# Will this change to a Trainium2 kernel pass its check?

The kernel runs 3 model parts in a row (persimmon, moonl, qwen317) on the 8 cores of one Trainium2 chip. It is written with Tile and Bass and kept as a source tree under src/, which a build step joins into one file. The check builds it, runs it in the instruction-level simulator with the race detector on, and compares the outputs with a reference. The source before the change passes.

## The change

~~~diff
--- a/src/common/exchange.py
+++ b/src/common/exchange.py
@@ -36,27 +36,35 @@
         for lo, hi, tile in chunks:
             last = ex.gather(tile[:], own[:, lo * n : hi * n])
     return chunks, last
-def to_rank0(ctx, stream, slot, mine, whole, behind=None, then=lambda: None):
+def to_rank0(ctx, stream, pieces, whole, behind=None, then=lambda: None):
     tc = ctx.tc
     with tc.collective(replica_groups=GROUP, shared_outs=[whole], sems=1, stream=stream) as cc:
         (got,) = cc.sems
         for arm in tc.SwitchCoreId([mybir.EngineType.Pool], n=128):
-            rank = arm.logical % CORES
+            rank, sent = arm.logical % CORES, []
             if rank:
                 peer = get_cc_xor_peer_info(arm.logical, rank)
-                send = cc.remote_dma(slot(rank), mine, remote_sem=got, pid=peer.peer_pid, routing_id=peer.peer_routing_id,
-                                     dma_engine_mask=peer.peer_dma_mask)
+                for slot, mine in pieces:
+                    sent.append(cc.remote_dma(slot(rank), mine, remote_sem=got, pid=peer.peer_pid, routing_id=peer.peer_routing_id,
+                                              dma_engine_mask=peer.peer_dma_mask))
             else:
                 total = sum(bin(get_cc_xor_peer_info(arm.logical + r, r).peer_dma_mask).count("1") for r in range(1, CORES))
                 cc.wait_entry_barrier(synchronizes=[whole])
-                send = ctx.nc.gpsimd.dma_start(out=slot(0), in_=mine)
-                cc.wait_inc(got, total, acquire=[whole])
+                for slot, mine in pieces:
+                    sent.append(ctx.nc.gpsimd.dma_start(out=slot(0), in_=mine))
+                cc.wait_inc(got, total * len(pieces), acquire=[whole])
                 then()
-            if behind is not None:
+            for send in sent if behind is not None else ():
                 order.after(ctx, send, behind, "others have the DMA engines")
-def publish(ctx, n, mine, tiles, behind):
-    whole = ctx.nc.dram_tensor(f"whole_{n}", [tiles, CORES, OWN, mine.shape[-1]], BF)
+def publish(ctx, name, n, y, blocks, behind=None):
+    count = sum(hi - lo for lo, hi in blocks)
+    whole, at, pieces, stores = ctx.nc.dram_tensor(f"whole_{name}", [count, CORES, OWN, y.shape[-1]], BF), 0, [], []
+    for lo, hi in blocks:
+        part = whole[at : at + hi - lo]
+        one = hi - lo == 1
+        pieces.append((lambda rank, part=part, one=one: part[0, rank] if one else part[:, rank], y[OWN * lo : OWN * hi, :]))
+        stores.append((ctx.outs[n][128 * lo : 128 * hi, :], part.rearrange("i r j f -> (i r j) f")))
+        at += hi - lo
     flat = whole[:, :, :, :].rearrange("i r j f -> (i r j) f")
-    to_rank0(ctx, f"publish_{n}", lambda rank: whole[:, rank, :, :], mine, flat, behind,
-             lambda: ctx.nc.gpsimd.dma_start(out=ctx.outs[n][:, :], in_=flat))
+    to_rank0(ctx, f"publish_{name}", pieces, flat, behind, lambda: [ctx.nc.gpsimd.dma_start(out=out, in_=in_) for out, in_ in stores])
 
--- a/src/common/places.py
+++ b/src/common/places.py
@@ -38,18 +38,17 @@
     "m_qT": (2, A + 10), "m_rot": (1.5, A + 12), "m_t1": (3, A + 13.5), "m_t2": (3, W + 121.5), "m_rotT": (1, W + 124.5),
     "m_qL": (5.75, A + 32), "m_p": (1.25, A + 56, A + 57.25, A + 58.5), "m_pT": (2, A + 18, A + 20), "m_mixL": (5.75, A + 24),
     "m_mixT": (2, A + 30), "m_one": (1 / 32, *(A + 55 + i / 32 for i in range(16))), "m_sq": (1, A + 38),
-    "m_x3": (6, A + 32), "m_n3": (3, A + 39), "m_h3": (2, A + 42), "m_h3_all": (7.5, W + 88.5, W + 91, W + 96),
-    "m_hid": (5, A + 44), "m_th": (1.25, A + 10, A + 11.25), "m_gate": (1.25, A + 12.5, A + 13.75),
-    "m_part": (3, A + 55, A + 58), "m_arrived": (3, A, A + 3, A + 6, A + 16, A + 19), "m_y1": (3, W + 116),
+    "m_x3": (6, A + 32), "m_n3": (3, A + 39), "m_h3": (1.5, A + 42), "m_h3_first": (0.5, A + 43.5), "m_h3_all_first": (3, W + 88.5), "m_h3_all": (6, W + 91.5, W + 97.5),
+    "m_hid": (4, A + 44), "m_hid_first": (1, A + 48), "m_th": (2, A + 8, A + 10), "m_gate": (2, A + 12, A + 14),
+    "m_part": (3, A + 55, A + 58, W + 103.5), "m_arrived": (3, A, A + 3, A + 16, A + 19, A + 39), "m_y1": (3, W + 116),
 }
 QWEN = {
     "k_past": (4, A + 10, W + 106.5, W + 84, W + 110.5), "v_past": (16, W),
     "q_kT": (8, W + 16, A + 24), "q_w_qkv": (16, W + 60), "q_w_o": (8, W + 76),
-    "q_sums": (1 / 32, A + 61), "q_sq": (1, A + 22.5), "q_n": (4, W + 119), "q_hT_own": (0.5, W + 123), "q_hT": (4, W + 24),
-    "q_h": (4, W + 31), "q_part": (1, W + 35), "q_arrived": (8, W + 36), "q_y2": (1, W + 44), "q_one": (0.125, W + 45),
-    "q_qk": (1, W + 45.125), "q_u": (1, W + 46.125), "q_t": (1, W + 47.125), "q_sq2": (1, W + 48.125), "q_qkv": (0.75, W + 49.125),
-    "q_qm": (1, W + 50), "q_p": (1, W + 51), "q_pT": (1, W + 52), "q_dot": (0.5, W + 53), "q_fresh": (0.0625, W + 53.5),
-    "q_mix": (0.125, W + 53.625),
+    "q_sums": (1 / 32, A + 61), "q_sq": (1, A + 22.5), "q_n": (4, W + 119), "q_hT_own": (0.5, W + 123), "q_hT": _const(4000, 4096),
+    "q_h": (4, W + 123.5), "q_arrived": (8, W + 106.5), "q_part": (1, A + 49), "q_y2": (1, A + 50), "q_one": (0.125, A + 61.25),
+    "q_qk": (1, A + 6), "q_u": (1, A + 7), "q_t": (1, A + 38), "q_sq2": (1, W + 84), "q_qkv": (0.75, W + 85), "q_qm": (1, W + 86),
+    "q_p": (1, W + 87), "q_pT": (1, W + 114.5), "q_dot": (0.5, W + 115.5), "q_fresh": (0.0625, A + 61.5), "q_mix": (0.125, A + 61.625),
 }
 PLACES = CONST | PERSIMMON | MOONL | QWEN
 
--- a/src/moonl/down.py
+++ b/src/moonl/down.py
@@ -1,51 +1,40 @@
 from src.common.arena import Banks
 from src.common.exchange import Exchange
 from src.common.pipeline import Pipeline
-from src.common.types import ALU, BF, ENGINES, F32, OWN, P
+from src.common.types import ALU, BF, F32, OWN, P
 from src.moonl import config as c
-ORDER = (4, 0, 1, 2, 3)
-def tile(ctx, plan, i, pipe, ring):
-    nc, part, banks = ctx.nc, ctx.tile("m_part", [P, c.WIDTH], BF), [ring.next([P, 512], F32) for _ in range(c.WIDTH // 512)]
-    with pipe.section() as s:
+FIRST = c.TILES - 1
+def begin(ctx, plan):
+    plan.arrived = {i: ctx.tile("m_arrived", [P, c.WIDTH], BF) for i in range(c.TILES)}
+    plan.y, plan.parts = ctx.tile("m_y1", [c.MY_TOKENS, c.WIDTH], BF), {}
+    plan.down, plan.down_ring, plan.sums = Pipeline(ctx, "m_down"), Banks(ctx, "m_down", range(4)), Banks(ctx, "m_sum", [6])
+def tile(ctx, plan, i):
+    nc, part = ctx.nc, ctx.tile("m_part", [P, c.WIDTH], BF)
+    banks = [plan.down_ring.next([P, 512], F32) for _ in range(c.WIDTH // 512)]
+    with plan.down.section() as s:
         for a, y in enumerate(banks):
             cols = slice(512 * a, 512 * a + 512)
             for k in range(c.HT):
-                last = nc.tensor.matmul(y[:], plan.hid[:, k, i].rearrange("p r j -> p (r j)"), plan.w_down[:, k, cols],
-                                        start=k == 0, stop=k == c.HT - 1)
+                hid = plan.hid_first[:, k, :] if i == FIRST else plan.hid[:, k, i].rearrange("p r j -> p (r j)")
+                last = nc.tensor.matmul(y[:], hid, plan.w_down[:, k, cols], start=k == 0, stop=k == c.HT - 1)
             engine = ("act", "dve")[(a + i) % 2]
             s.wait(engine, "full", s.add("full", last))
             s.add(engine, nc.scalar.mul(part[:, cols], y[:], 0.5) if engine == "act" else nc.vector.tensor_scalar_mul(part[:, cols], y[:], 0.5))
-        s.finish([plan.hid, plan.w_down], "full")
+        s.finish([plan.hid_first if i == FIRST else plan.hid, plan.w_down], "full")
         s.finish([part, *banks], "act", "dve")
-    return part
-def collect(ctx, plan, tiles, ring, done=None):
+    plan.parts[i] = part
+def send(ctx, plan, stream, tiles):
+    with Exchange(ctx, [plan.arrived[i][:] for i in tiles], stream) as ex:
+        for i in tiles:
+            ex.scatter(plan.arrived[i][:], plan.parts[i][:], "R (S j) f -> S (R j) f", j=OWN)
+def collect(ctx, plan, tiles, done=lambda a: None):
     n = c.MY_TOKENS
     lo, hi = OWN * min(tiles), OWN * (max(tiles) + 1)
     for a in range(0, c.WIDTH, 512):
-        y = ring.next([n, 512], F32)
+        y = plan.sums.next([n, 512], F32)
         for t, i in enumerate(tiles):
             ctx.nc.tensor.matmul(y[:], ctx.const.pick_i[:, i, :n], plan.arrived[i][:, a : a + 512], start=t == 0,
                                  stop=t == len(tiles) - 1)
         ctx.nc.vector.tensor_tensor(plan.y[lo:hi, a : a + 512], y[lo:hi, :], plan.x3[lo:hi, a : a + 512], ALU.add)
-        if done:
-            done(a // 512)
-def run(ctx, plan, squares, normed, send):
-    plan.arrived = {i: ctx.tile("m_arrived", [P, c.WIDTH], BF) for i in ORDER}
-    plan.y = ctx.tile("m_y1", [c.MY_TOKENS, c.WIDTH], BF)
-    pipe, ring, sums = Pipeline(ctx, "m_down"), Banks(ctx, "m_down", range(6)), Banks(ctx, "m_sum", [6, 7])
-    def scatter(ex, i, part):
-        ex.scatter(plan.arrived[i][:], part[:], "R (S j) f -> S (R j) f", j=OWN)
-    first, *rest = ORDER
-    with ctx.tc.manual_schedule(engines=ENGINES):
-        with Exchange(ctx, [plan.arrived[first][:]], "m_first") as ex:
-            scatter(ex, first, tile(ctx, plan, first, pipe, ring))
-        parts = [tile(ctx, plan, rest[0], pipe, ring)]
-        collect(ctx, plan, [first], sums, squares)
-        normed()
-        parts.append(tile(ctx, plan, rest[1], pipe, ring))
-        send()
-        with Exchange(ctx, [plan.arrived[i][:] for i in rest], "m_down") as ex:
-            for n, i in enumerate(rest):
-                scatter(ex, i, parts[n] if n < 2 else tile(ctx, plan, i, pipe, ring))
-    return lambda: collect(ctx, plan, rest, sums)
+        done(a // 512)
 
--- a/src/moonl/oproj.py
+++ b/src/moonl/oproj.py
@@ -1,10 +1,9 @@
-from src.common import norms, turn
+from src.common import evac, exchange, norms, turn
 from src.common.arena import Banks
-from src.common.exchange import gather_chunks
 from src.common.pipeline import Pipeline
-from src.common.types import ACT, AX, BF, F32, P
+from src.common.types import ACT, AX, BF, CORES, F32, OWN, P
 from src.moonl import config as c
-CHUNKS = (2, 4, 6)
+STEP = 6
 def project(ctx, plan):
     nc, n, one = ctx.nc, c.MY_TOKENS, ctx.tile("m_one", [P, 8], F32)
     ring = Banks(ctx, "m_x3", [4, 5, 6])
@@ -32,7 +31,17 @@
         nc.vector.tensor_scalar_mul(rows[:, 512 * k : 512 * k + 512], y[:], one[:n, 4:5])
     for k, y in enumerate(ys):
         nc.scalar.copy(plan.x3[:, 512 * k : 512 * k + 512], y[:])
-    own = ctx.tile("m_h3", [P, c.KT * n], BF)
-    turn.with_gain(ctx, Banks(ctx, "m_turn3", [0, 1]), rows, lambda k: own[:, k * n : k * n + n], "moonl_g_m", step=2)
-    plan.hg, plan.hg_arrived = gather_chunks(ctx, "m_norm", "m_h3_all", own, n, CHUNKS)
+    turn_and_share(ctx, plan, rows)
+def turn_and_share(ctx, plan, rows):
+    n, rest = c.MY_TOKENS, c.MY_TOKENS - OWN
+    first, own = ctx.tile("m_h3_first", [P, c.KT, OWN], BF), ctx.tile("m_h3", [P, c.KT, rest], BF)
+    ring = Banks(ctx, "m_turn3", [0, 1])
+    for k in range(0, c.KT, STEP):
+        ps = ring.next([P, STEP, n], BF)
+        turn.blocks(ctx, ps, rows, k, STEP, c.KT)
+        evac.copy(ctx, first[:, k : k + STEP, :], ps[:, :, rest:], on="act")
+        evac.copy(ctx, own[:, k : k + STEP, :], ps[:, :, :rest], on="dve")
+    plan.hg_first = ctx.tile("m_h3_all_first", [P, CORES, c.KT * OWN], BF)
+    exchange.gather(ctx, "m_first_norm", plan.hg_first[:], first[:].rearrange("p k t -> p (k t)"))
+    plan.hg, plan.hg_arrived = exchange.gather_chunks(ctx, "m_norm", "m_h3_all", own[:].rearrange("p k t -> p (k t)"), rest, (STEP, STEP))
 
--- a/src/moonl/up.py
+++ b/src/moonl/up.py
@@ -2,49 +2,55 @@
 from src.common.pipeline import Pipeline
 from src.common.types import ACT, ALU, BF, CORES, F32, OWN, P
 from src.moonl import config as c
-RING, SLOTS = 6, 2
-def run(ctx, plan):
-    nc, n = ctx.nc, c.MY_TOKENS
-    plan.hid = ctx.tile("m_hid", [P, c.HT, c.TILES, CORES, OWN], BF)
-    ring = Banks(ctx, "m_gu", range(2, 2 + RING))
-    banks = [ring.next([P, 4, n], F32) for _ in range(RING)]
-    ths, gates = ([ctx.tile(name, [P, 4, n], F32) for _ in range(SLOTS)] for name in ("m_th", "m_gate"))
-    with Pipeline(ctx, "m_up", ("full", "act", "mid", "dve")).section() as s:
-        begun = 0
-        for m in range(c.HT):
-            ys = {}
-            for half in range(2):
-                for part in range(2):
-                    s.wait("tensor", "dve", (begun - RING) // 2 + 1)
-                    ys[half, part] = banks[begun % RING]
-                    begun += 1
-            step = 1 if m == 0 else len(plan.hg)
-            for first in range(0, len(plan.hg), step):
-                for (half, part), y in ys.items():
-                    for lo, hi, h in plan.hg[first : first + step]:
-                        h4 = h[:].rearrange("p r (k t) -> p r k t", t=n)
-                        for k in range(lo, hi):
-                            last = nc.tensor.matmul(y[:], plan.w_gu[:, part, k, 128 * m : 128 * m + 128],
-                                                    h4[:, 4 * half : 4 * half + 4, k - lo, :], start=k == 0, stop=k == c.KT - 1)
-                    if hi == c.KT:
-                        full = s.add("full", last)
-                        _finish(ctx, plan, s, m, half, part, y, full, ths, gates)
+REST = c.TILES - 1
+def gain(ctx, plan):
+    for k in range(c.KT):
+        w = plan.w_gu[:, :, k, :]
+        ctx.nc.vector.tensor_scalar_mul(w, w, ctx.const.col("moonl_g_m", k))
+def begin(ctx, plan):
+    plan.pipe, plan.ring = Pipeline(ctx, "m_up", ("full", "act", "mid", "dve")), Banks(ctx, "m_gu", range(4))
+    plan.hid_first = ctx.tile("m_hid_first", [P, c.HT, P], BF)
+    plan.hid = ctx.tile("m_hid", [P, c.HT, REST, CORES, OWN], BF)
+def _finish(ctx, s, full, gate, up, out):
+    nc = ctx.nc
+    th, g = ctx.tile("m_th", [P, 512], F32), ctx.tile("m_gate", [P, 512], F32)
+    s.wait("act", "full", full[0])
+    s.wait("dve", "act", s.add("act", nc.scalar.activation(th[:], gate[:], ACT.Tanh, scale=0.5)))
+    s.wait("dve", "full", full[1])
+    mid = s.add("mid", nc.vector.scalar_tensor_tensor(g[:], th[:], 1.0, gate[:], ALU.add, ALU.mult))
+    s.wait("dve", "mid", mid)
+    in0, in1 = (t.rearrange("p (r i j) -> p r i j", r=CORES, j=OWN) for t in (g[:], up[:])) if len(out.shape) == 4 else (g[:], up[:])
+    s.add("dve", nc.vector.tensor_tensor(out, in0, in1, ALU.mult))
+    s.finish([th], "act", "dve")
+    s.finish([g], "mid", "dve")
+def first(ctx, plan):
+    nc, n = ctx.nc, OWN
+    banks = [plan.ring.next([P, 512], F32) for _ in range(2)]
+    h = plan.hg_first[:].rearrange("p r (k t) -> p r k t", t=n)
+    with plan.pipe.section() as s:
+        full = []
+        for part, y in enumerate(banks):
+            for m in range(c.HT):
+                for k in range(c.KT):
+                    last = nc.tensor.matmul(y[:, 128 * m : 128 * m + 128], plan.w_gu[:, part, k, 128 * m : 128 * m + 128], h[:, :, k, :],
+                                            start=k == 0, stop=k == c.KT - 1)
+            full.append(s.add("full", last))
+        _finish(ctx, s, full, *banks, plan.hid_first[:].rearrange("p m t -> p (m t)"))
+        s.finish([plan.w_gu, plan.hg_first], "full")
+        s.finish([plan.hid_first, *banks], "dve")
+def columns(ctx, plan, m):
+    nc, n = ctx.nc, REST * OWN
+    banks = [plan.ring.next([P, 512], F32) for _ in range(2)]
+    with plan.pipe.section() as s:
+        full = []
+        for part, y in enumerate(banks):
+            for lo, hi, h in plan.hg:
+                h4 = h[:].rearrange("p r (k t) -> p r k t", t=n)
+                for k in range(lo, hi):
+                    last = nc.tensor.matmul(y[:], plan.w_gu[:, part, k, 128 * m : 128 * m + 128], h4[:, :, k - lo, :],
+                                            start=k == 0, stop=k == c.KT - 1)
+            full.append(s.add("full", last))
+        _finish(ctx, s, full, *banks, plan.hid[:, m].rearrange("p i r j -> p r i j"))
         s.finish([plan.w_gu, *(h for _, _, h in plan.hg)], "full")
-        s.finish([plan.hid, *banks, *ths, *gates], "dve")
-def _finish(ctx, plan, s, m, half, part, y, full, ths, gates):
-    nc, pair = ctx.nc, s.count["dve"]
-    th, gate = ths[pair % SLOTS], gates[pair % SLOTS]
-    if part == 0:
-        s.wait("act", "full", full)
-        s.wait("act", "dve", pair - SLOTS + 1)
-        s.wait("dve", "act", s.add("act", nc.scalar.activation(th[:], y[:], ACT.Tanh, scale=0.5)))
-        s.add("mid", nc.vector.scalar_tensor_tensor(gate[:], th[:], 1.0, y[:], ALU.add, ALU.mult))
-        return
-    out = plan.hid[:, m, :, 4 * half : 4 * half + 4, :].rearrange("p i r j -> p r i j")
-    g4, u4 = (t.rearrange("p r (i j) -> p r i j", j=OWN) for t in (gate[:], y[:]))
-    s.wait("dve", "full", full)
-    s.wait("dve", "mid", s.count["mid"])
-    for a in range(4):
-        last = nc.vector.tensor_tensor(out[:, a], g4[:, a], u4[:, a], ALU.mult)
-    s.add("dve", last)
+        s.finish([plan.hid, *banks], "dve")
 
--- a/src/qwen317/attention.py
+++ b/src/qwen317/attention.py
@@ -4,7 +4,7 @@
 from src.qwen317 import config as c
 def scores(ctx, plan):
     nc, one = ctx.nc, plan.one
-    ps = Banks(ctx, "q_qT", [5]).next([P, c.ROWS], BF)
+    ps = Banks(ctx, "q_qT", [4]).next([P, c.ROWS], BF)
     nc.tensor.transpose(ps[:], plan.qkv[:, 0, :], ctx.const.ident[:])
     qm = ctx.tile("q_qm", [P, c.BATCH, c.PAIR], BF)
     nc.vector.tensor_tensor(qm[:], ps[:, : c.PAIR].unsqueeze(1).broadcast_to([P, c.BATCH, c.PAIR]), plan.of_batch[:], ALU.mult)
@@ -30,7 +30,7 @@
     nc.vector.tensor_scalar(plan.fresh[:], plan.own_row[:], one[:, 16:17], one[:, 18:19], ALU.mult, ALU.mult)
 def mix(ctx, plan):
     nc = ctx.nc
-    ps, pT = Banks(ctx, "q_pT", [7]).next([P, c.ST, c.ROWS], BF), ctx.tile("q_pT", [P, c.ST, c.ROWS], BF)
+    ps, pT = Banks(ctx, "q_pT", [4]).next([P, c.ST, c.ROWS], BF), ctx.tile("q_pT", [P, c.ST, c.ROWS], BF)
     for k in range(c.ST):
         nc.tensor.transpose(ps[:, k, :], plan.p[:, 128 * k : 128 * k + 128], ctx.const.ident[:])
     evac.copy(ctx, pT[:], ps[:])
@@ -44,8 +44,4 @@
     plan.mix = ctx.tile("q_mix", [P, 3 * c.BATCH], BF)
     nc.gpsimd.memset(plan.mix[:, c.PAIR :], 0.0)
     evac.copy(ctx, plan.mix[:, : c.PAIR], out[:].rearrange("p d b -> p (d b)"))
-def run(ctx, plan):
-    s = scores(ctx, plan)
-    softmax(ctx, plan, s)
-    mix(ctx, plan)
 
--- a/src/qwen317/heads.py
+++ b/src/qwen317/heads.py
@@ -3,7 +3,7 @@
 from src.common.types import ACT, ALU, BF, F32
 from src.qwen317 import config as c
 def project(ctx, plan):
-    ps = Banks(ctx, "q_qkv", [4]).next([c.ROWS, 4, c.HEAD], F32)
+    ps = Banks(ctx, "q_qkv", [5]).next([c.ROWS, 4, c.HEAD], F32)
     for k in range(c.KT):
         ctx.nc.tensor.matmul(ps[:], plan.h[:, k, :], plan.w_qkv[:, k, :], start=k == 0, stop=k == c.KT - 1)
     return ps
--- a/src/qwen317/out.py
+++ b/src/qwen317/out.py
@@ -4,12 +4,12 @@
 from src.qwen317 import config as c
 from src.qwen317.take import OWN
 def begin(ctx, plan, y1):
-    plan.part_ps, plan.parts = Banks(ctx, "q_o", [3]).next([P, 512], F32), ctx.tile("q_arrived", [P, CORES, 512], BF)
+    plan.part_ps, plan.parts = Banks(ctx, "q_o", [7]).next([P, 512], F32), ctx.tile("q_arrived", [P, CORES, 512], BF)
     ctx.nc.gpsimd.memset(plan.parts[:], 0.0)
     for a in range(4):
         lo = 512 * a % c.BEFORE
         ctx.nc.tensor.matmul(plan.part_ps[32 * a : 32 * a + 32, :], plan.source[OWN, :], y1[OWN, lo : lo + 512], start=True, stop=False)
-def run(ctx, plan):
+def send(ctx, plan):
     nc, ps = ctx.nc, plan.part_ps
     for d in range(2):
         for a in range(4):
@@ -17,8 +17,10 @@
                              start=False, stop=d == 1)
     part = ctx.tile("q_part", [P, 512], BF)
     nc.scalar.copy(part[:], ps[:])
-    exchange.to_rank0(ctx, "out", lambda r: plan.parts[:, r, :], part[:], plan.parts[:])
-    y = Banks(ctx, "q_y2", [0]).next([P, 512], F32)
+    exchange.to_rank0(ctx, "out", [(lambda r: plan.parts[:, r, :], part[:])], plan.parts[:])
+def store(ctx, plan):
+    nc = ctx.nc
+    y = Banks(ctx, "q_y2", [4]).next([P, 512], F32)
     for r in range(CORES):
         nc.tensor.matmul(y[:], ctx.const.ident[:], plan.parts[:, r, :], start=r == 0, stop=r == CORES - 1)
     y2 = ctx.tile("q_y2", [P, 512], BF)
--- a/src/qwen317/take.py
+++ b/src/qwen317/take.py
@@ -18,7 +18,7 @@
     nc.vector.tensor_copy(n[OWN, c.BEFORE :], n[OWN, : c.WIDTH - c.BEFORE])
 def send(ctx, plan):
     nc = ctx.nc
-    spread, ps = plan.n[OWN, :].rearrange("t (p k) -> t k p", k=c.KT), Banks(ctx, "q_hT", [7]).next([P, c.KT, c.BATCH], BF)
+    spread, ps = plan.n[OWN, :].rearrange("t (p k) -> t k p", k=c.KT), Banks(ctx, "q_hT", [4]).next([P, c.KT, c.BATCH], BF)
     for k in range(c.KT):
         nc.tensor.transpose(ps[:, k, :], spread[:, k, :], ctx.const.ident[OWN, OWN])
     own, plan.hT = ctx.tile("q_hT_own", [P, c.KT * c.BATCH], BF), ctx.tile("q_hT", [P, CORES, c.KT * c.BATCH], BF)
--- a/src/schedule.py
+++ b/src/schedule.py
@@ -1,7 +1,7 @@
 from src.common import exchange
 from src.common.arena import Banks
+from src.common.types import ENGINES
 from src.moonl import attention as m_attention
-from src.moonl import config as m
 from src.moonl import down as m_down
 from src.moonl import latent
 from src.moonl import loads as m_loads
@@ -68,39 +68,56 @@
     m_attention.run(ctx, plan)
     m_attention.lift(ctx, plan)
     ctx.stage()
+    m_up.gain(ctx, plan)
     m_oproj.run(ctx, plan)
     ctx.stage()
-    ring = Banks(ctx, "kT", [2, 3])
+    ring = Banks(ctx, "kT", [4, 5])
     for quarter in (0, 1):
         q_loads.turn_keys(ctx, after, quarter, keys[quarter], ring)
     ctx.stage()
     q_loads.gain(ctx, after)
     ctx.stream.hold(plan.hg_arrived)
     q_loads.values(ctx, after)
-    m_up.run(ctx, plan)
-    exchange.publish(ctx, 0, plan.y0[:], p.TILES, plan.hg_arrived)
-    ctx.stage()
-    ctx.const.log_and_exp(ctx)
-    finish = m_down.run(ctx, plan, lambda a: take.squares(ctx, after, plan.y, a), lambda: take.normed(ctx, after, plan.y),
-                        lambda: take.send(ctx, after))
-    ctx.stage()
-    def rest():
-        for quarter in (2, 3):
-            q_loads.turn_keys(ctx, after, quarter, keys[quarter], ring)
-        out.begin(ctx, after, plan.y)
-        finish()
-    return rest
-def qwen(ctx, before, plan, rest_before):
-    take.copies(ctx, plan)
-    ps = q_heads.project(ctx, plan)
-    rest_before()
-    q_heads.norm_and_turn(ctx, plan, ps)
-    exchange.publish(ctx, 1, before.y[:], m.TILES, plan.arrived)
-    q_attention.run(ctx, plan)
-    out.run(ctx, plan)
+    return lambda: [q_loads.turn_keys(ctx, after, quarter, keys[quarter], ring) for quarter in (2, 3)]
+def moonl_mlp_and_qwen(ctx, before, plan, turn_keys):
+    m_up.begin(ctx, before)
+    m_down.begin(ctx, before)
+    with ctx.tc.manual_schedule(engines=ENGINES):
+        m_up.first(ctx, before)
+        m_down.tile(ctx, before, m_down.FIRST)
+        m_down.send(ctx, before, "m_first", (m_down.FIRST,))
+        m_up.columns(ctx, before, 0)
+        m_down.collect(ctx, before, (m_down.FIRST,), lambda a: take.squares(ctx, plan, before.y, a))
+        ctx.const.log_and_exp(ctx)
+        take.normed(ctx, plan, before.y)
+        turn_keys()
+        take.send(ctx, plan)
+        m_up.columns(ctx, before, 1)
+        take.copies(ctx, plan)
+        ps = q_heads.project(ctx, plan)
+        m_up.columns(ctx, before, 2)
+        q_heads.norm_and_turn(ctx, plan, ps)
+        s = q_attention.scores(ctx, plan)
+        out.begin(ctx, plan, before.y)
+        m_up.columns(ctx, before, 3)
+        q_attention.softmax(ctx, plan, s)
+        m_down.tile(ctx, before, 0)
+        q_attention.mix(ctx, plan)
+        m_down.tile(ctx, before, 1)
+        out.send(ctx, plan)
+        m_down.send(ctx, before, "m_down", (0, 1))
+        m_down.tile(ctx, before, 2)
+        m_down.tile(ctx, before, 3)
+        m_down.send(ctx, before, "m_down_2", (2, 3))
+        m_down.collect(ctx, before, (0, 1))
+        out.store(ctx, plan)
+        m_down.collect(ctx, before, (2, 3))
+    exchange.publish(ctx, "1_a", 1, before.y, [(0, 2), (4, 5)])
+    exchange.publish(ctx, "1_b", 1, before.y, [(2, 4)])
 def run(ctx):
     first, second = Persimmon(), Moonl()
     finish, third = persimmon(ctx, first, second)
-    rest = moonl(ctx, second, third, finish)
-    qwen(ctx, second, third, rest)
+    turn_keys = moonl(ctx, second, third, finish)
+    exchange.publish(ctx, "0", 0, second.y0, [(0, p.TILES)], second.hg_arrived)
+    moonl_mlp_and_qwen(ctx, second, third, turn_keys)
 
~~~

## Review

The change moves many arena places and splits the Moonlight MLP in two parts. This read asks where each place in src/common/places.py lies before the change, names such as m_h3, m_hid and m_arrived among them.

~~~text
$ cat -n src/common/places.py | sed -n '1,70p'
1	SBUF_KB = 207.5
2	W, A = 16.5, 145.0
3	def _const(byte, size):
4	    return (size / 1024, byte / 1024)
5	CONST = {
6	    "ident": _const(0, 256), "mask": _const(256, 256), "ones": _const(512, 256), "pick": _const(768, 32),
7	    "vec": _const(800, 480), "eps": (32 / 1024, 1280 / 1024, 1312 / 1024), "own16": _const(1344, 32), "own": _const(1376, 192),
8	    "source": _const(9248, 64), "vec_rows": _const(1632, 256), "vec_raw": _const(1888, 256), "pick_i": _const(2848, 1152),
9	    "stats": (160 / 1024, *((2144 + 160 * i) / 1024 for i in range(4))),
10	    "rows": _const(4000, 4096),
11	    "x_own": _const(8096, 4096),
12	    "q_raw": _const(8096, 1024), "own_row": _const(9120, 64), "head": _const(9184, 32), "head_block": _const(9216, 32),
13	    "table": _const(12192, 3072), "swing": _const(15264, 1536),
14	    "m_turn_k": _const(12192, 512), "m_turn_q": _const(12704, 512), "m_cs": _const(13216, 256),
15	    "q_table": _const(13472, 2048), "of_batch": _const(15520, 1024),
16	}
17	PERSIMMON = {
18	    "w_qkv_in": (24, W + 24), "w_qkv": (24, W),
19	    "w_o": (16, *(W + 24 + 16 * a for a in range(4))),
20	    "w_up": (16, *(W + 88.5 + 16 * m for m in range(2))),
21	    "w_down": (8, W, W + 8, W + 16, W + 120.5),
22	    "h": (24, A), "b_qkv": (1.5, A + 59.5), "bias": (1.5, W + 124.5), "moments": (1 / 32, A + 56.5), "first_moments": (1 / 32, A + 56.625), "all_moments": (1 / 4, A + 56.75), "x_mine": (4, A + 47), "b_col": (1, A + 57),
23	    "x": (4, *(W + 88.5 + 4 * i for i in range(6))), "n1": (4, *(W + 112.5 + 4 * i for i in range(3))),
24	    "qT": (6, A + 24), "kT": (3, A + 30), "v": (3, A + 33), "sq": (2, A + 36), "qn": (2, A + 38, A + 40), "turned": (1, A + 42, A + 43),
25	    "tmp": (2, A + 44), "p": (1.5, A + 47, A + 48.5, A + 50), "pT": (1.5, A + 51.5, A + 53, A + 54.5),
26	    "one": (1 / 32, *(A + 56 + i / 32 for i in range(16))), "mix_out": (3, A + 56.5), "mix_in": (3, A + 59.5),
27	    "cs": (0.5, A + 46), "gains": (0.5, A + 46.5),
28	    "x1": (8, A + 24), "n2": (4, A + 32), "h2": (3, A + 36), "h2_all": (9, A, A + 3, A + 9, A + 15),
29	    "hid": (12, A + 39), "relu": (1.5, A + 51, A + 52.5, A + 54), "y0": (4, A + 51),
30	    "part": (6, A + 56, A + 32), "arrived": (6, *(A + 6 * a for a in range(4))),
31	}
32	MOONL = {
33	    "m_w_q": (54, W + 24), "m_w_kv": (10.5, W + 78),
34	    "m_w_lift": (18, W + 88.5), "m_w_kT": (9, W + 106.5),
35	    "m_w_o": (12, W, W + 12, A + 39),
36	    "m_w_gu": (24, W + 24), "m_w_down": (12, W + 48),
37	    "m_n1": (3, W + 115.5), "m_h": (2, W + 118.5), "m_lat_own": (1, W + 120.5), "m_lat": (5, A), "m_latT": (5, A + 5),
38	    "m_qT": (2, A + 10), "m_rot": (1.5, A + 12), "m_t1": (3, A + 13.5), "m_t2": (3, W + 121.5), "m_rotT": (1, W + 124.5),
39	    "m_qL": (5.75, A + 32), "m_p": (1.25, A + 56, A + 57.25, A + 58.5), "m_pT": (2, A + 18, A + 20), "m_mixL": (5.75, A + 24),
40	    "m_mixT": (2, A + 30), "m_one": (1 / 32, *(A + 55 + i / 32 for i in range(16))), "m_sq": (1, A + 38),
41	    "m_x3": (6, A + 32), "m_n3": (3, A + 39), "m_h3": (2, A + 42), "m_h3_all": (7.5, W + 88.5, W + 91, W + 96),
42	    "m_hid": (5, A + 44), "m_th": (1.25, A + 10, A + 11.25), "m_gate": (1.25, A + 12.5, A + 13.75),
43	    "m_part": (3, A + 55, A + 58), "m_arrived": (3, A, A + 3, A + 6, A + 16, A + 19), "m_y1": (3, W + 116),
44	}
45	QWEN = {
46	    "k_past": (4, A + 10, W + 106.5, W + 84, W + 110.5), "v_past": (16, W),
47	    "q_kT": (8, W + 16, A + 24), "q_w_qkv": (16, W + 60), "q_w_o": (8, W + 76),
48	    "q_sums": (1 / 32, A + 61), "q_sq": (1, A + 22.5), "q_n": (4, W + 119), "q_hT_own": (0.5, W + 123), "q_hT": (4, W + 24),
49	    "q_h": (4, W + 31), "q_part": (1, W + 35), "q_arrived": (8, W + 36), "q_y2": (1, W + 44), "q_one": (0.125, W + 45),
50	    "q_qk": (1, W + 45.125), "q_u": (1, W + 46.125), "q_t": (1, W + 47.125), "q_sq2": (1, W + 48.125), "q_qkv": (0.75, W + 49.125),
51	    "q_qm": (1, W + 50), "q_p": (1, W + 51), "q_pT": (1, W + 52), "q_dot": (0.5, W + 53), "q_fresh": (0.0625, W + 53.5),
52	    "q_mix": (0.125, W + 53.625),
53	}
54	PLACES = CONST | PERSIMMON | MOONL | QWEN
~~~

The places table showed rows at constant byte 4000 with 4096 bytes, where the change also puts q_hT, and it showed k_past with four places of 4 KB. This read asks in what order src/schedule.py loads and uses these tiles.

~~~text
$ cat -n src/schedule.py | sed -n '1,80p'
1	from src.common import exchange
2	from src.common.arena import Banks
3	from src.moonl import attention as m_attention
4	from src.moonl import config as m
5	from src.moonl import down as m_down
6	from src.moonl import latent
7	from src.moonl import loads as m_loads
8	from src.moonl import oproj as m_oproj
9	from src.moonl import query
10	from src.moonl import up as m_up
11	from src.moonl.plan import Plan as Moonl
12	from src.persimmon import attention, down, heads, ln1, ln2, loads, oproj, up
13	from src.persimmon import config as p
14	from src.persimmon.plan import Plan as Persimmon
15	from src.qwen317 import attention as q_attention
16	from src.qwen317 import heads as q_heads
17	from src.qwen317 import loads as q_loads
18	from src.qwen317 import out, take
19	from src.qwen317.plan import Plan as Qwen
20	def persimmon(ctx, plan, after):
21	    loads.x(ctx, plan, (0,))
22	    loads.qkv(ctx, plan)
23	    loads.mine(ctx, plan)
24	    loads.x(ctx, plan, (1,))
25	    ctx.const.first(ctx)
26	    heads.load_tables(ctx, plan, slice(0, 1))
27	    loads.biases(ctx, plan)
28	    attention.run(ctx, plan, oproj.begin(ctx, plan))
29	    loads.up(ctx, plan)
30	    loads.down(ctx, plan)
31	    ctx.stage()
32	    ctx.const.blocks(ctx)
33	    oproj.run(ctx, plan)
34	    ln2.run(ctx, plan)
35	    ctx.stream.hold(plan.hg_arrived)
36	    m_loads.q(ctx, after)
37	    up.run(ctx, plan)
38	    m_loads.lift(ctx, after)
39	    ctx.stage()
40	    m_loads.tables(ctx, after)
41	    q_loads.masks(ctx, later := Qwen())
42	    q_loads.tables(ctx, later)
43	    finish = down.run(ctx, plan, lambda a: moonl_begins(ctx, plan, after, a), lambda a: load_ahead(ctx, plan, after, a))
44	    ctx.stage()
45	    return finish, later
46	def load_ahead(ctx, before, plan, a):
47	    if a:
48	        ctx.stream.hold(before.sent[a])
49	        m_loads.o(ctx, plan, a - 1)
50	    if a == 1:
51	        m_loads.turn_lift(ctx, plan)
52	def moonl_begins(ctx, before, plan, a):
53	    plan.y0 = before.y
54	    if a < latent.CHUNKS:
55	        latent.squares(ctx, plan, a)
56	    if a == latent.CHUNKS - 1:
57	        latent.norm(ctx, plan)
58	def moonl(ctx, plan, after, finish_before):
59	    latent.turn_own(ctx, plan)
60	    latent.project(ctx, plan)
61	    query.run(ctx, plan)
62	    finish_before()
63	    ctx.stream.hold(plan.lat_arrived)
64	    keys = [q_loads.keys(ctx, quarter) for quarter in range(4)]
65	    m_loads.mlp(ctx, plan)
66	    q_loads.weights(ctx, after)
67	    latent.turn_all(ctx, plan)
68	    m_attention.run(ctx, plan)
69	    m_attention.lift(ctx, plan)
70	    ctx.stage()
71	    m_oproj.run(ctx, plan)
72	    ctx.stage()
73	    ring = Banks(ctx, "kT", [2, 3])
74	    for quarter in (0, 1):
75	        q_loads.turn_keys(ctx, after, quarter, keys[quarter], ring)
76	    ctx.stage()
77	    q_loads.gain(ctx, after)
78	    ctx.stream.hold(plan.hg_arrived)
79	    q_loads.values(ctx, after)
80	    m_up.run(ctx, plan)
~~~

This grep asks who uses the name rows in src/, whose bytes 4000 to 8096 now also carry q_hT.

~~~text
$ grep -rnE '"rows"|\.rows\b|x_own|log_and_exp' src
src/qwen317/loads.py:12:    ctx.stream.rows(plan.w_o, ctx.ins["qwen317_w_o"], order="(k p) c -> p k c")
src/moonl/attention.py:49:                softmax.rows(ctx, p[:, :n], s[:, :n], one[: c.ROWS, :], ctx.nc.vector)
src/moonl/loads.py:10:    ctx.stream.rows(plan.w_kv, ctx.ins["moonl_w_kv"])
src/moonl/loads.py:11:    ctx.stream.rows(plan.w_q, ctx.ins["moonl_w_q"], 4, view=plan.w_q.rearrange("p k h e -> p k (h e)"))
src/moonl/loads.py:14:    ctx.stream.rows(plan.w_lift, ctx.ins["moonl_w_lift"], order="(k p) c -> p k c", view=plan.w_lift.rearrange("p k h e -> p k (h e)"))
src/moonl/loads.py:17:    ctx.stream.rows(tile, ctx.ins["moonl_w_o"][:, 512 * a : 512 * a + 512], order="(k p) c -> p k c")
src/moonl/loads.py:24:    ctx.stream.rows(plan.w_down, ctx.ins["moonl_w_down"], order="(k p) c -> p k c")
src/schedule.py:83:    ctx.const.log_and_exp(ctx)
src/common/consts.py:26:    def log_and_exp(self, ctx):
src/common/consts.py:31:        self.log_and_exp(ctx)
src/common/places.py:10:    "rows": _const(4000, 4096),
src/common/places.py:11:    "x_own": _const(8096, 4096),
src/persimmon/down.py:23:    nc.tensor.matmul(y[:], ctx.const.ones[64:65, :n], plan.rows[64:65, cols], start=True, stop=False)
src/persimmon/attention.py:51:        normed[0] = ln1.rows(ctx, plan, 0)
src/persimmon/attention.py:71:            normed[i + 1] = ln1.rows(ctx, plan, i + 1)
src/persimmon/attention.py:78:        normed[AHEAD + 1] = ln1.rows(ctx, plan, AHEAD + 1)
src/persimmon/attention.py:86:                softmax.rows(ctx, p[:, :n], s[:, :n], one, nc.vector)
src/persimmon/attention.py:96:                    normed[ahead + 1] = ln1.rows(ctx, plan, ahead + 1)
src/persimmon/loads.py:13:    plan.x = ctx.tile("x_own", [c.MY_TOKENS, c.WIDTH], BF)
src/persimmon/loads.py:20:    plan.rows = ctx.tile("rows", [96, c.WIDTH], BF)
src/persimmon/loads.py:24:    small(ctx, plan.rows[32:33, :], ctx.ins["persimmon_b_o"].unsqueeze(0), "gpsimd")
src/persimmon/loads.py:25:    small(ctx, plan.rows[64:65, :], ctx.ins["persimmon_b_down"].unsqueeze(0), "gpsimd")
src/persimmon/loads.py:30:        ctx.stream.rows(tile, ctx.ins[weight][:, width * a : width * a + width], order=order)
src/persimmon/oproj.py:13:        ctx.nc.tensor.matmul(plan.x1_ps[a][:], ctx.const.ones[32:33, :n], plan.rows[32:33, cols], start=True, stop=False)
~~~

The places arithmetic needs the model constants, which places.py did not show. This grep looks through src/ for lines that set a constant: which values do WIDTH, KT, HT, TILES, BATCH and OWN have?

~~~text
$ grep -rnE '^[A-Z_0-9, ]+ ?=' src
src/qwen317/config.py:1:BATCH, WIDTH, HEAD, PAST, HEADS_A_KEY = 16, 2048, 128, 512, 2
src/qwen317/config.py:2:BEFORE = 1536
src/qwen317/config.py:3:EPS = 1e-6
src/qwen317/config.py:4:SCALE = 0.088388348
src/qwen317/config.py:5:KT = WIDTH // 128
src/qwen317/config.py:6:ST = PAST // 128
src/qwen317/config.py:7:GROUPS = 4
src/qwen317/config.py:8:PAIR = HEADS_A_KEY * BATCH
src/qwen317/config.py:9:ROWS = GROUPS * PAIR
src/qwen317/config.py:10:SOURCE = 7
src/qwen317/config.py:11:EIGHT = ("core_a", "core_b", "hbm")
src/qwen317/config.py:12:SHARDS = {
src/qwen317/take.py:5:OWN = slice(64, 80)
src/moonl/latent.py:5:CHUNKS = c.WIDTH // 512
src/moonl/down.py:6:ORDER = (4, 0, 1, 2, 3)
src/moonl/config.py:2:TOKENS, WIDTH, HEADS, NOPE, ROT, LAT, HIDDEN = 640, 1536, 12, 128, 64, 384, 4096
src/moonl/config.py:3:HEAD_Q = NOPE + ROT
src/moonl/config.py:4:EPS = 1e-6
src/moonl/config.py:5:SCALE = 0.093819419
src/moonl/config.py:6:TILES = TOKENS // 128
src/moonl/config.py:7:KT = WIDTH // 128
src/moonl/config.py:8:LT = LAT // 128
src/moonl/config.py:9:PAIRS = HEADS // 2
src/moonl/config.py:10:MY_TOKENS = TILES * OWN
src/moonl/config.py:11:ROWS = PAIRS * OWN
src/moonl/config.py:12:MY_HIDDEN = HIDDEN // CORES
src/moonl/config.py:13:HT = MY_HIDDEN // 128
src/moonl/config.py:14:EIGHT = ("core_a", "core_b", "hbm")
src/moonl/config.py:15:SHARDS = {"moonl_w_gate": (None, EIGHT), "moonl_w_up": (None, EIGHT), "moonl_w_down": (EIGHT, None)}
src/moonl/up.py:5:RING, SLOTS = 6, 2
src/moonl/attention.py:6:ORDER = (4, 3, 2, 1, 0)
src/moonl/attention.py:7:BEHIND = 2
src/moonl/oproj.py:7:CHUNKS = (2, 4, 6)
src/common/warm.py:3:BANK = 7
src/common/arena.py:3:KB = 1024
src/common/arena.py:4:BANK = 2 * KB
src/common/arena.py:5:SIZE = {"bfloat16": 2, "float32": 4}
src/common/stream.py:3:RING = 10
src/common/stream.py:4:_SYNC = mybir.DependencyInfo(mybir.DependencyClass.Sync, mybir.DependencyReason.DATA)
src/common/order.py:2:_SYNC = mybir.DependencyInfo(mybir.DependencyClass.Sync, mybir.DependencyReason.DATA)
(90 lines in all)
~~~

This read asks how src/common/exchange.py orders its sends, which sharing and barrier rules it uses, and what gather, scatter and gather_chunks do with the tile given.

~~~text
$ cat -n src/common/exchange.py | sed -n '1,65p'
1	from concourse import mybir
2	from concourse.replica_groups import get_cc_xor_peer_info
3	from src.common import order
4	from src.common.types import BF, CORES, GROUP, OWN, P
5	class Exchange:
6	    def __init__(self, ctx, outs, stream):
7	        self.ctx = ctx
8	        self.block = ctx.tc.collective(replica_groups=GROUP, shared_outs=outs, sems=len(outs), stream=stream)
9	    def __enter__(self):
10	        self.handle, self.sent = self.block.__enter__(), 0
11	        return self
12	    def __exit__(self, *error):
13	        return self.block.__exit__(*error)
14	    def _send(self, out, in_, **pattern):
15	        cc, sem = self.handle, self.handle.sems[self.sent]
16	        self.sent += 1
17	        inc = cc.remote_dma_broadcast_einops(out, in_, remote_sem=sem, **pattern)
18	        self.trigger = cc.last_trigger
19	        return cc.wait_inc(sem, inc, acquire=[out])
20	    def gather(self, out, in_, pattern="R p f -> S p R f", **sizes):
21	        return self._send(out, in_, repeat=pattern, sizes=sizes or None)
22	    def scatter(self, out, in_, pattern="R p S f -> S p R f", **sizes):
23	        return self._send(out, in_, rearrange=pattern, sizes=sizes or None)
24	def gather(ctx, stream, out, in_, pattern="R p f -> S p R f", **sizes):
25	    with Exchange(ctx, [out], stream) as ex:
26	        wait = ex.gather(out, in_, pattern, **sizes)
27	    ctx.trigger = ex.trigger
28	    return wait
29	def scatter(ctx, stream, out, in_, pattern="R p S f -> S p R f", **sizes):
30	    with Exchange(ctx, [out], stream) as ex:
31	        return ex.scatter(out, in_, pattern, **sizes)
32	def gather_chunks(ctx, stream, place, own, n, counts):
33	    cuts = [sum(counts[:k]) for k in range(len(counts) + 1)]
34	    chunks = [(lo, hi, ctx.tile(place, [P, CORES, (hi - lo) * n], BF)) for lo, hi in zip(cuts, cuts[1:])]
35	    with Exchange(ctx, [tile[:] for _, _, tile in chunks], stream) as ex:
36	        for lo, hi, tile in chunks:
37	            last = ex.gather(tile[:], own[:, lo * n : hi * n])
38	    return chunks, last
39	def to_rank0(ctx, stream, slot, mine, whole, behind=None, then=lambda: None):
40	    tc = ctx.tc
41	    with tc.collective(replica_groups=GROUP, shared_outs=[whole], sems=1, stream=stream) as cc:
42	        (got,) = cc.sems
43	        for arm in tc.SwitchCoreId([mybir.EngineType.Pool], n=128):
44	            rank = arm.logical % CORES
45	            if rank:
46	                peer = get_cc_xor_peer_info(arm.logical, rank)
47	                send = cc.remote_dma(slot(rank), mine, remote_sem=got, pid=peer.peer_pid, routing_id=peer.peer_routing_id,
48	                                     dma_engine_mask=peer.peer_dma_mask)
49	            else:
50	                total = sum(bin(get_cc_xor_peer_info(arm.logical + r, r).peer_dma_mask).count("1") for r in range(1, CORES))
51	                cc.wait_entry_barrier(synchronizes=[whole])
52	                send = ctx.nc.gpsimd.dma_start(out=slot(0), in_=mine)
53	                cc.wait_inc(got, total, acquire=[whole])
54	                then()
55	            if behind is not None:
56	                order.after(ctx, send, behind, "others have the DMA engines")
57	def publish(ctx, n, mine, tiles, behind):
58	    whole = ctx.nc.dram_tensor(f"whole_{n}", [tiles, CORES, OWN, mine.shape[-1]], BF)
59	    flat = whole[:, :, :, :].rearrange("i r j f -> (i r j) f")
60	    to_rank0(ctx, f"publish_{n}", lambda rank: whole[:, rank, :, :], mine, flat, behind,
61	             lambda: ctx.nc.gpsimd.dma_start(out=ctx.outs[n][:, :], in_=flat))
~~~

The pipeline sections decide part of what the new manual code waits for. This read asks how src/common/pipeline.py builds semaphores, counts and finish edges.

~~~text
$ cat -n src/common/pipeline.py | sed -n '1,70p'
1	ENGINE = {"act": "scalar", "dve": "vector"}
2	class Pipeline:
3	    def __init__(self, ctx, name, counters=("full", "act", "dve")):
4	        self.ctx, self.name, self.sections = ctx, name, 0
5	        self.sem = {c: ctx.tc.alloc_semaphore(f"{name}_{c}") for c in counters}
6	    def section(self):
7	        self.sections += 1
8	        return Section(self)
9	class Section:
10	    def __init__(self, pipe):
11	        self.nc, self.sem, self.done = pipe.ctx.nc, pipe.sem, {}
12	        self.count = dict.fromkeys(pipe.sem, 0)
13	        self.guard = pipe.ctx.tc.tile_critical(name=f"{pipe.name}_{pipe.sections}", done=self.done)
14	    def __enter__(self):
15	        self.guard.__enter__()
16	        return self
17	    def __exit__(self, *error):
18	        return self.guard.__exit__(*error)
19	    def add(self, counter, instruction):
20	        instruction.then_inc(self.sem[counter], 1)
21	        self.count[counter] += 1
22	        return self.count[counter]
23	    def wait(self, engine, counter, count):
24	        if count > 0:
25	            getattr(self.nc, ENGINE.get(engine, engine)).wait_ge(self.sem[counter], count)
26	    def finish(self, tiles, *counters):
27	        for c in counters:
28	            if self.count[c]:
29	                self.done.setdefault((self.sem[c], self.count[c]), []).extend(tiles)
~~~

The pipeline lines showed that each Section restarts its counts at 0 on semaphores kept by the Pipeline, and in the diff up.py now allocates m_th and m_gate inside a section. The section question needs the written rules. This grep asks which pages of docs/ speak of tile_critical and manual_schedule, so that the rules on allocation, clears and order can be read.

~~~text
$ grep -rnE 'tile_critical|manual_schedule|done=' docs
(library or docs, not printed)
~~~

The docs grep pointed to lines 140 to 194 of docs/trainium-docs/programming-models/02-tile.md, among other lines and pages. This read asks what done= orders, and what a manual schedule does when an instruction's wait lies behind another on an engine.

~~~text
$ cat -n docs/trainium-docs/programming-models/02-tile.md | sed -n '140,218p'
(library or docs, not printed)
~~~

The page 02-tile.md said that done values count from section entry, that with done= Tile holds each instruction of the section until prior work on its tensors is finished, that a manual region refuses nc.any where one of the listed engines is among those nc.any may choose, and that the compile stops when an instruction of the region needs a pool slot which nothing frees but an instruction written after it on its own engine. The PSUM moves need a list of who holds which bank. This grep asks for every Banks or bank call in src/ together with each use of nc.any.

~~~text
$ grep -rnE 'Banks\(|mem\.bank|nc\.any|\.any\.|^ENGINES|warm|BANK' src
src/qwen317/attention.py:7:    ps = Banks(ctx, "q_qT", [5]).next([P, c.ROWS], BF)
src/qwen317/attention.py:11:    s = Banks(ctx, "q_s", [6]).next([c.ROWS, c.PAST], F32)
src/qwen317/attention.py:33:    ps, pT = Banks(ctx, "q_pT", [7]).next([P, c.ST, c.ROWS], BF), ctx.tile("q_pT", [P, c.ST, c.ROWS], BF)
src/qwen317/attention.py:37:    out = Banks(ctx, "q_mix", [5]).next([P, 2, c.BATCH], F32)
src/qwen317/take.py:21:    spread, ps = plan.n[OWN, :].rearrange("t (p k) -> t k p", k=c.KT), Banks(ctx, "q_hT", [7]).next([P, c.KT, c.BATCH], BF)
src/qwen317/heads.py:6:    ps = Banks(ctx, "q_qkv", [4]).next([c.ROWS, 4, c.HEAD], F32)
src/qwen317/out.py:7:    plan.part_ps, plan.parts = Banks(ctx, "q_o", [3]).next([P, 512], F32), ctx.tile("q_arrived", [P, CORES, 512], BF)
src/qwen317/out.py:21:    y = Banks(ctx, "q_y2", [0]).next([P, 512], F32)
src/moonl/latent.py:22:    turn.with_gain(ctx, Banks(ctx, "m_turn", [6, 7]), plan.n1, lambda k: plan.h[:, k, :], "moonl_g_a")
src/moonl/latent.py:25:    ps = Banks(ctx, "m_kv", [0]).next([n, c.LAT + c.ROT], F32)
src/moonl/latent.py:39:    plan.latT, ring = ctx.tile("m_latT", [P, c.LT + 1, c.TOKENS], BF), Banks(ctx, "m_latT", [6, 7])
src/moonl/down.py:35:    pipe, ring, sums = Pipeline(ctx, "m_down"), Banks(ctx, "m_down", range(6)), Banks(ctx, "m_sum", [6, 7])
src/moonl/query.py:7:    plan.qT, ring = ctx.tile("m_qT", [P, c.HEADS, n], BF), Banks(ctx, "m_q", [4, 5])
src/moonl/query.py:16:    rot, ring = ctx.tile("m_rot", [n, c.HEADS, c.ROT], BF), Banks(ctx, "m_rot", [1, 2])
src/moonl/query.py:26:    ps = Banks(ctx, "m_rotT", [3]).next([P, c.PAIRS, n], BF)
src/moonl/query.py:32:    plan.qL, ring = ctx.tile("m_qL", [P, c.LT, c.TILES, 2, c.PAIRS, 16], BF), Banks(ctx, "m_qL", [0, 1, 2, 4, 5])
src/moonl/up.py:9:    ring = Banks(ctx, "m_gu", range(2, 2 + RING))
src/moonl/attention.py:33:    one_bank, two_banks = Banks(ctx, "m_s", [0, 1, 2, 3]), Banks(ctx, "m_s2", [0, 2])
src/moonl/attention.py:34:    ps_t, ps_m, waiting, pTs = Banks(ctx, "m_pT", [4, 5]), Banks(ctx, "m_mix", [6, 7]), [], {}
src/moonl/attention.py:65:    plan.mixT, ring = ctx.tile("m_mixT", [P, c.HEADS, n], BF), Banks(ctx, "m_lift", [0, 2])
src/moonl/loads.py:41:    plan.w_kT, ring = ctx.tile("m_w_kT", [P, c.HEADS, c.LAT], BF), Banks(ctx, "m_kT", [7, 6])
src/moonl/oproj.py:10:    ring = Banks(ctx, "m_x3", [4, 5, 6])
src/moonl/oproj.py:36:    turn.with_gain(ctx, Banks(ctx, "m_turn3", [0, 1]), rows, lambda k: own[:, k * n : k * n + n], "moonl_g_m", step=2)
src/schedule.py:73:    ring = Banks(ctx, "kT", [2, 3])
src/common/warm.py:3:BANK = 7
src/common/warm.py:5:    ps = Banks(ctx, "warm", [BANK]).next([P, 512], F32)
src/common/arena.py:4:BANK = 2 * KB
src/common/arena.py:23:        return self.ps.tile(shape, dtype, name=name, tag=self._tag(name), offset=bank * BANK)
src/common/arena.py:32:        return self.mem.bank(self.name, shape, dtype, bank)
src/common/consts.py:60:        turned = ctx.mem.bank("vecT", [P, count], BF, 7)
src/common/types.py:7:ENGINES = {mybir.EngineType.PE, mybir.EngineType.Activation, mybir.EngineType.DVE}
src/persimmon/down.py:30:    pipe, ring, sums = Pipeline(ctx, "down"), Banks(ctx, "down", range(6)), Banks(ctx, "sum", [6])
src/persimmon/ln2.py:1:from src.common import norms, turn, warm
src/persimmon/ln2.py:26:    warm.pe(ctx, 8, values)
src/persimmon/ln2.py:28:    own, ring = ctx.tile("h2", [P, c.KT * n], BF), Banks(ctx, "turn2", [6, 7])
src/persimmon/ln2.py:30:    warm.pe(ctx, 7, values)
src/persimmon/up.py:10:    ring = Banks(ctx, "up", range(RING))
src/persimmon/attention.py:2:from src.common import evac, order, softmax, turn, warm
src/persimmon/attention.py:32:    ps_qk, ps_v, ps_t, ps_m = (Banks(ctx, name, [bank]) for name, bank in (("qk", 0), ("v", 1), ("turn", 6), ("mix", 7)))
src/persimmon/attention.py:33:    one_bank, two_banks, ps_ln = Banks(ctx, "s", [2, 3, 4]), Banks(ctx, "s2", [2, 4]), Banks(ctx, "ln1", [5])
(45 lines in all)
~~~

The bank list and the places leave no two live tiles on the same bytes in the written order so far. Open are the collective rules. This grep asks where lib/concourse/tile.py defines collective, remote_dma, wait_entry_barrier and streams.

~~~text
$ grep -rnE 'def (collective|remote_dma|wait_inc|wait_entry_barrier|_check|remote_dma_broadcast|SwitchCoreId)|stream' lib/concourse/tile.py
(library or docs, not printed)
~~~

Here the persimmon down stage matters as the twin of the new code: does src/persimmon/down.py use manual order, sections, tile and exchange in the same way?

~~~text
$ cat -n src/persimmon/down.py | sed -n '1,70p'
1	from src.common.arena import Banks
2	from src.common.exchange import Exchange
3	from src.common.pipeline import Pipeline
4	from src.common.types import ALU, BF, CORES, ENGINES, F32, OWN, P
5	from src.persimmon import config as c
6	CHUNKS = c.WIDTH // 512
7	HALVES = ((0, 1, 2, 3), (4, 5))
8	def section(ctx, plan, a, tiles, part, pipe, ring):
9	    nc, banks = ctx.nc, [ring.next([P, 512], F32) for _ in tiles]
10	    with pipe.section() as s:
11	        for i, y in zip(tiles, banks):
12	            for k in range(c.HT):
13	                last = nc.tensor.matmul(y[:], plan.hid[:, k, i].rearrange("p r j -> p (r j)"), plan.w_down[a][:, k, :],
14	                                        start=k == 0, stop=k == c.HT - 1)
15	            engine, copy = (("act", nc.scalar.copy), ("dve", nc.vector.tensor_copy))[i % 2]
16	            s.wait(engine, "full", s.add("full", last))
17	            s.add(engine, copy(part[:, i, :], y[:]))
18	        s.finish([plan.hid, plan.w_down[a]], "full")
19	        s.finish([part, *banks], "act", "dve")
20	def collect(ctx, plan, a, ring):
21	    nc, n, cols = ctx.nc, c.MY_TOKENS, slice(512 * a, 512 * a + 512)
22	    y = ring.next([n, 512], F32)
23	    nc.tensor.matmul(y[:], ctx.const.ones[64:65, :n], plan.rows[64:65, cols], start=True, stop=False)
24	    for i in range(c.TILES):
25	        nc.tensor.matmul(y[:], ctx.const.pick_i[:, i, :], plan.arrived[a][:, i, :], start=False, stop=i == c.TILES - 1)
26	    nc.vector.tensor_tensor(plan.y[:, cols], y[:], plan.x1[:, cols], ALU.add)
27	def run(ctx, plan, done, after):
28	    plan.sent, plan.arrived = [], [ctx.tile("arrived", [P, c.TILES, 512], BF) for _ in range(CHUNKS)]
29	    plan.y = ctx.tile("y0", [c.MY_TOKENS, c.WIDTH], BF)
30	    pipe, ring, sums = Pipeline(ctx, "down"), Banks(ctx, "down", range(6)), Banks(ctx, "sum", [6])
31	    def finish(a):
32	        if a >= 0:
33	            collect(ctx, plan, a, sums)
34	            done(a)
35	    with Exchange(ctx, [t[:] for t in plan.arrived], "down") as ex, ctx.tc.manual_schedule(engines=ENGINES):
36	        for a in range(CHUNKS):
37	            part = ctx.tile("part", [P, c.TILES, 512], BF)
38	            section(ctx, plan, a, HALVES[0], part, pipe, ring)
39	            finish(a - 1)
40	            section(ctx, plan, a, HALVES[1], part, pipe, ring)
41	            plan.sent.append(ex.scatter(plan.arrived[a][:], part[:], "R (S j) i f -> S (R j) i f", j=OWN))
42	            after(a)
43	    return lambda: finish(CHUNKS - 1)
~~~

The tile.py grep pointed to remote_dma at line 1108. This read asks what increments one transfer gives.

~~~text
$ cat -n lib/concourse/tile.py | sed -n '1108,1187p'
(library or docs, not printed)
~~~

In src/common/exchange.py total is the number of engines in the peers' masks, so two transfers from each peer fit total times len(pieces).

## Verdict

1. The change splits the Moonlight MLP (tile 4 first), interleaves it with Qwen in one manual region, folds moonl_g_m into w_gu, moves places and banks, and publishes in pieces.
2. Banks: the new order uses m_gu and m_down on 0 to 3, turned keys on 4 and 5, q_hT, q_qT, q_pT and q_y2 on 4, q_qkv and q_mix on 5, sums and q_s on 6, q_o on 7. Each tile's last reader precedes the next owner in written order, so no cycle.
3. Bytes: q_hT reuses rows, last read in persimmon down.py line 23, called through finish_before. q_arrived reuses k_past quarters 1 and 3 after turn_keys. The new A places meet tiles read earlier. Collectives name remote-written tiles in shared_outs.
4. Semaphores: 02-tile.md lines 147 and 157 count done= values from section entry and hold back increments, so restarted counts are safe. _finish waits for act, full and mid.
5. Rank 0 in to_rank0 waits for total times len(pieces), where total adds up the engines in the masks of the seven peers and each peer sends every piece once.
6. Values: tile 4 is columns 64 to 80, the others 0 to 64; views keep r, i, j order.
7. Open: m_th and m_gate are allocated inside a section, and the number of streams. The greatest risk is a refusal, judged unlikely.

Forecast: passes.

## The check

~~~text
tile_stack_persimmon_moonl_qwen317.py: 44 modules, 1592 lines
Relative error of output 0 in the simulator: 3.826e-03
Relative error of output 1 in the simulator: 5.263e-03
Relative error of output 2 in the simulator: 5.614e-03
1 passed
~~~

## What the pass rests on

The check passed, with relative errors up to 5.614e-03, so the tiles allocated in a section and the streams were accepted. The change rests on waits written by hand in src/moonl/up.py. The question is what the check reports when DVE no longer waits for the up half.

In _finish of src/moonl/up.py the wait of DVE on full at full[1] guards the PSUM bank of the up projection. PE writes the gate bank first and the up bank afterwards, and Tile adds no waits between the instructions of a section body. The waits on act and mid cover just the gate bank, the tanh and the product g. Without the wait, the last tensor_tensor of DVE can read the up bank while PE is still writing it, so the race detector should report PE's matmul against DVE's read.

~~~diff
--- a/src/moonl/up.py
+++ b/src/moonl/up.py
@@ -16,7 +16,6 @@
     th, g = ctx.tile("m_th", [P, 512], F32), ctx.tile("m_gate", [P, 512], F32)
     s.wait("act", "full", full[0])
     s.wait("dve", "act", s.add("act", nc.scalar.activation(th[:], gate[:], ACT.Tanh, scale=0.5)))
-    s.wait("dve", "full", full[1])
     mid = s.add("mid", nc.vector.scalar_tensor_tensor(g[:], th[:], 1.0, gate[:], ALU.add, ALU.mult))
     s.wait("dve", "mid", mid)
     in0, in1 = (t.rearrange("p (r i j) -> p r i j", r=CORES, j=OWN) for t in (g[:], up[:])) if len(out.shape) == 4 else (g[:], up[:])
~~~

The build should succeed and the simulated run should stop with a RaceCondition between a PE matmul write and the DVE tensor_tensor read of an m_gu bank, likely already in the section of tile 4.

~~~text
tile_stack_persimmon_moonl_qwen317.py: 44 modules, 1591 lines
E   concourse.bass_interp.WorkerRaceCondition: Worker process crashed during simulation: 1 (exit code 1), 2 (exit code 1), 3 (exit code 1), 4 (exit code 1), 5 (exit code 1), 6 (exit code 1), 7 (exit code 1), 8 (exit code 1)
E   Worker 1 raised bass_rust.PsumBankConflict: PSUM bank conflict (core 0): DVE READ(m_gu_3604) and the earlier PE WRITE(m_gu_3604) both use PSUM bank 1, partitions 0-31, and nothing orders them: the earlier instruction is PE instruction #3010 and engine DVE is only synchronized with PE instructions through #2962. Two engines may not access one 2048-byte PSUM bank within the same 32-partition quadrant at the same time, reads included and whether or not their bytes overlap (here partitions 0-127 on PE and 0-127 on DVE): the bank is one single-ported RAM per partition and the hardware does not arbitrate. On trn2 the NEFF runs to completion and NRT reports TRAINIUM_NC_ERROR_TYPE_PSUM_COLLISION (NRT_EXEC_COMPLETED_WITH_ERR, code 1004), a colliding read can return corrupted data and a colliding Activation or DVE write is mostly dropped; measured for every pairing of a PE write, an Activation read or write and a DVE read or write in one block, clean across quadrants and across banks. Order the two with a semaphore wait, or put them on different banks. (neuron-cc's scheduler fences such pa
E   Prior Instruction I-3702 :  PE Matmult out=[dt.float32@m_gu_3604_set+384:[[512, 128], [1, 128]]] in=[dt.bfloat16@m_h3_all_first_3332_set+176:[[1536, 128], [192, 8], [1, 16]], dt.bfloat16@m_w_gu_2879_set+12160:[[12288, 128], [1, 128]]] start_tensor_calc=False stop_tensor_calc=True tile_size=(128, 128) tile_position=(0, 0)  update:S[m_up_full]++1 layer=timed_kernel
E   Current Instruction I-3710 : DVE TensorTensor wait:S[m_up_mid]>=1 out=[dt.bfloat16@m_hid_first_3593_set:[[512, 128], [1, 512]]] in=[dt.float32@m_gate_3704_set:[[512, 128], [1, 512]], dt.float32@m_gu_3604_set:[[512, 128], [1, 512]]] op=AluOpType.mult  update:S[m_up_dve]++1 layer=timed_kernel
E   Prior WRITE AP: PhysicalAccessPattern(ap=[[512, 128], [1, 128]], offset=384, dtype=dt.float32, dynamic_ap_info=None, memref='m_gu_3604', memsetref='m_gu_3604_set', shape_register=None, bass_ap=None)
E   Current READ AP: PhysicalAccessPattern(ap=[[512, 128], [1, 512]], offset=0, dtype=dt.float32, dynamic_ap_info=None, memref='m_gu_3604', memsetref='m_gu_3604_set', shape_register=None, bass_ap=None)
E   Prior Instruction Traceback:
E     File "test_sim_stack_persimmon_moonl_qwen317.py", line 1161, in test_tile_stack_persimmon_moonl_qwen317
E       _rtest()
E     File "test_sim_stack_persimmon_moonl_qwen317.py", line 867, in test_tile_stack_persimmon_moonl_qwen317
E       _ret = tile_stack_persimmon_moonl_qwen317_kernel(tc, ins, outs)
E     File "src/main.py:10, in tile_stack_persimmon_moonl_qwen317_kernel
E       schedule__run(ctx)
E     File "src/schedule.py:122, in schedule__run
E       schedule__moonl_mlp_and_qwen(ctx, second, third, turn_keys)
E     File "src/schedule.py:86, in schedule__moonl_mlp_and_qwen
E       moonl_up__first(ctx, before)
E     File "src/moonl/up.py:34, in moonl_up__first
E       last = nc.tensor.matmul(y[:, 128 * m : 128 * m + 128], plan.w_gu[:, part, k, 128 * m : 128 * m + 128], h[:, :, k, :],
E   Current Instruction Traceback:
E     File "test_sim_stack_persimmon_moonl_qwen317.py", line 1161, in test_tile_stack_persimmon_moonl_qwen317
E       _rtest()
E     File "test_sim_stack_persimmon_moonl_qwen317.py", line 867, in test_tile_stack_persimmon_moonl_qwen317
E       _ret = tile_stack_persimmon_moonl_qwen317_kernel(tc, ins, outs)
E     File "src/main.py:10, in tile_stack_persimmon_moonl_qwen317_kernel
E       schedule__run(ctx)
E     File "src/schedule.py:122, in schedule__run
E       schedule__moonl_mlp_and_qwen(ctx, second, third, turn_keys)
E     File "src/schedule.py:86, in schedule__moonl_mlp_and_qwen
E       moonl_up__first(ctx, before)
E     File "src/moonl/up.py:37, in moonl_up__first
E       moonl_up___finish(ctx, s, full, *banks, plan.hid_first[:].rearrange("p m t -> p (m t)"))
E     File "src/moonl/up.py:22, in moonl_up___finish
E       s.add("dve", nc.vector.tensor_tensor(out, in0, in1, common_types__ALU.mult))
E   (The other workers' errors are in this exception's `raised`, and on stderr.)
1 failed
~~~

## Why

The changed kernel passed, with relative errors up to 5.614e-03. In src/moonl/up.py, PE fills the gate bank and then the up bank of m_gu, and adds one to m_up_full after each; DVE waits for the second count before its tensor_tensor reads the up bank. With that wait removed, worker 1 reported PsumBankConflict in the section of tile 4: DVE's read of m_gu_3604 against PE's earlier write in PSUM bank 1, with nothing ordering them. The runs do not isolate the bank and place moves, the split publish or the folded gain.

In both versions that passed, DVE waited on full before multiplying by the up projection in PSUM; the changed version without that wait failed.

Read before the verdict: src/common/places.py:1-70, src/schedule.py:1-80, src/common/exchange.py:1-65, src/common/pipeline.py:1-70, docs/trainium-docs/programming-models/02-tile.md:140-218, src/persimmon/down.py:1-70, lib/concourse/tile.py:1108-1187.
